# Will this change to a Trainium2 kernel pass its check?

The kernel runs 3 model parts in a row (pe, gru, lumina) on the 8 cores of one Trainium2 chip. It is written with Tile and Bass and kept as a source tree under src/, which a build step joins into one file. The check builds it, runs it in the instruction-level simulator with the race detector on, and compares the outputs with a reference. The source before the change passes.

## The change

~~~diff
--- a/src/lumina/attention.py
+++ b/src/lumina/attention.py
@@ -6,7 +6,6 @@
     nc, sb = k.nc, k.sb
     maxima, rows, probs, done = {}, {}, {}, {}
     turns[2].hold(k.pe)
-    k.pe.after(k.act, v)
     for h in range(HEADS):
         ps = sb.bank(BANKS_MAX[h])
         for t in range(TILES):
@@ -24,6 +23,7 @@
             inst = nc.tensor.matmul(ps[:, t * TOKENS : (t + 1) * TOKENS], lhsT=sb.l_ka[:, h, t * P : (t + 1) * P], rhs=sb.l_qa[:, h], start=True, stop=True)
         k.act.after(k.pe, k.pe.mark(inst))
         probs[h] = k.act.mark(nc.scalar.activation(out=sb.l_PT[:, h].rearrange("p t n -> p (t n)"), in_=ps, func=ACT.Exp, scale=SCALE))
+    k.pe.after(k.act, v)
     row(0)
     row(1)
     score(0)
--- a/src/lumina/plan.py
+++ b/src/lumina/plan.py
@@ -67,12 +67,4 @@
     ("l_y", V0 + 29696, (P, 12, 32), BF, "l_down", "end"),
     ("l_yn", V0 + 30464, (32, 1536), BF, "l_down", "end"),
 )
-AFTER_TRUNK = ("l_recv", "l_h2all", "l_rsall", "l_u", "l_bgu", "l_PT", "l_lnr", "l_rl", "l_m2", "l_send", "l_x2", "l_x2b", "l_c", "l_sq2", "l_rstd", "l_h2", "l_hid", "l_sg", "l_y", "l_yn", "g_yT")
-def trunk_use(rows):
-    return [row[0] for row in rows if row[0] not in AFTER_TRUNK]
-HEADS_USE = ("k_mats", "k_minus", "v_cols", "pe_x2", "pe_y0", "g_hT", "g_w_o", "g_b_o", "g_yT", "l_qa", "l_ka", "l_va", "l_m2", "l_PT", "l_lnr", "l_rl", "l_mix", "l_w_o", "l_send", "l_recv")
-END_USE = (
-    "k_mats", "k_eps", "v_cols", "w_dn_last", "pe_hid", "pe_x2", "pe_y0", "pe_y0n", "g_yT", "g_y1", "l_mod", "l_g2", "l_recv", "l_x2", "l_xT", "l_x2b", "l_c",
-    "l_sq2", "l_rstd", "l_h2", "l_h2all", "l_rsall", "l_w_gate", "l_w_up", "l_w_down", "l_sh2", "l_bgu", "l_u", "l_sg", "l_hid", "l_send", "l_y", "l_yn",
-)
 
--- a/src/schedule.py
+++ b/src/schedule.py
@@ -5,7 +5,7 @@
 from src.common.warm import warm
 from src.gru import layer as gru
 from src.gru.output import rows as rows_of
-from src.lumina import enter, fold, plan, project
+from src.lumina import enter, fold, project
 from src.lumina import layer as lumina
 from src.lumina import mlp as mlp_of_lumina
 from src.pe import layer as pe
@@ -17,7 +17,7 @@
     sb = k.sb
     y0, y0_last, y1 = Rows(k, "y0", 10, 768), Rows(k, "y0_last", 10, 256), Rows(k, "y1", 6, 768)
     y2 = [Rows(k, "y2a", 2, 768), Rows(k, "y2b", 2, 768)]
-    with passage(k, "trunk", plan.trunk_use(sb.rows), (), (y0, y1)):
+    with passage(k, "all", [row[0] for row in sb.rows], (y0, y1), (y0_last, *y2)):
         y, entry, angles = pe.run(k)
         angles.spread(k)
         ones, folded, y0_rows = enter.blank(k), fold.Fold(k), mlp.RowsOf(k, y, banks.of("rows0"))
@@ -41,25 +41,20 @@
         k.x.arrived(k.pool, "nall")
         wide_rows, narrow_rows = (0, sb.pe_y0n[:, 0, 0:768], (k.act, wide)), (8, sb.pe_y0n[0:32, 1, 0:768], (k.act, narrow))
         k.x.to_first([y0.pieces(k, wide_rows, narrow_rows), y1.pieces(k, (4, sb.g_y1[0:32, 1], (k.act, last)))])
-        for out in (y0, y1):
-            out.sent(k)
         turns, v = project.run(k, folded, angles.mark, ones, seventh.some)
-    early = gru.Early(k, g)
-    with passage(k, "heads", plan.HEADS_USE):
+        early, shifted = gru.Early(k, g), []
         lumina.weigh_heads(k, turns, v, early, lambda: mlp.output_chunk(k, y, 7, seventh.ps, seventh.mark))
-    shifted = []
-    sixth = mlp.LateChunk(k, 6, banks.of("down_late"), [(k.dve, k.dve.n)])
-    def send_early():
-        free = (k.act, k.act.n), (k.dve, k.dve.n)
-        mark = early.rows()
-        shifted.append(mlp_of_lumina.shift_columns(k, free))
-        sixth.some(16)
-        k.x.arrived(k.pool, "att1")
-        k.x.to_first([y1.pieces(k, (0, sb.g_y1[0:64, 0], mark))])
-    def send_rows(part, rows, *ready):
-        k.x.to_first([y2[part].pieces(k, (0, rows, *ready))])
-        y2[part].sent(k)
-    with passage(k, "end", plan.END_USE, (y0, y1), (y0_last, *y2)):
+        sixth = mlp.LateChunk(k, 6, banks.of("down_late"), [(k.dve, k.dve.n)])
+        def send_early():
+            free = (k.act, k.act.n), (k.dve, k.dve.n)
+            mark = early.rows()
+            shifted.append(mlp_of_lumina.shift_columns(k, free))
+            sixth.some(16)
+            k.x.arrived(k.pool, "att1")
+            k.x.to_first([y1.pieces(k, (0, sb.g_y1[0:64, 0], mark))])
+        def send_rows(part, rows, *ready):
+            k.x.to_first([y2[part].pieces(k, (0, rows, *ready))])
+            y2[part].sent(k)
         x2 = lumina.middle(k, x, send_early, sixth.some)
         mlp.output_chunk(k, y, 6, sixth.ps, sixth.mark)
         wide, narrow = mlp.late_rows(k, y, banks.of("rows0_late"))
~~~

## Review

No result has been printed yet. The change merges three passages into one in src/schedule.py and moves a wait of the tensor engine in src/lumina/attention.py. What does src/schedule.py do in full before the change, and what does it import for the passages?

~~~text
$ cat -n src/schedule.py | sed -n '1,80p'
1	from concourse import mybir
2	from src.common import banks, tables
3	from src.common.results import Rows
4	from src.common.sections import passage
5	from src.common.warm import warm
6	from src.gru import layer as gru
7	from src.gru.output import rows as rows_of
8	from src.lumina import enter, fold, plan, project
9	from src.lumina import layer as lumina
10	from src.lumina import mlp as mlp_of_lumina
11	from src.pe import layer as pe
12	from src.pe import mlp
13	def run(k):
14	    with k.tc.manual_schedule(engines={mybir.EngineType.SP}):
15	        stages(k)
16	def stages(k):
17	    sb = k.sb
18	    y0, y0_last, y1 = Rows(k, "y0", 10, 768), Rows(k, "y0_last", 10, 256), Rows(k, "y1", 6, 768)
19	    y2 = [Rows(k, "y2a", 2, 768), Rows(k, "y2b", 2, 768)]
20	    with passage(k, "trunk", plan.trunk_use(sb.rows), (), (y0, y1)):
21	        y, entry, angles = pe.run(k)
22	        angles.spread(k)
23	        ones, folded, y0_rows = enter.blank(k), fold.Fold(k), mlp.RowsOf(k, y, banks.of("rows0"))
24	        weights = lumina.Late(k)
25	        g, late = gru.run(k, entry, weights.beside, folded, angles.make)
26	        x, free = enter.norm_and_send(k, g, late, lambda: y0_rows.turn(range(3)))
27	        weights.behind()
28	        folded.scale()
29	        folded.weights()
30	        last = rows_of(k, sb.l_xT[:, 0:6], (k.dve, x), banks.of("rows1_late"), sb.g_y1[:, 1], k.act)
31	        y0_rows.turn(range(3, 6))
32	        wide, narrow = y0_rows.copy(slice(0, 768))
33	        for line, mark in free:
34	            k.pe.after(line, mark)
35	        project.seed(k, folded, (0,))
36	        seventh = mlp.LateChunk(k, 7, banks.of("down_last"), [(k.act, last)])
37	        seventh.some(20)
38	        k.pe.after(k.act, narrow)
39	        project.seed(k, folded, (1,))
40	        enter.blank_rows(k)
41	        k.x.arrived(k.pool, "nall")
42	        wide_rows, narrow_rows = (0, sb.pe_y0n[:, 0, 0:768], (k.act, wide)), (8, sb.pe_y0n[0:32, 1, 0:768], (k.act, narrow))
43	        k.x.to_first([y0.pieces(k, wide_rows, narrow_rows), y1.pieces(k, (4, sb.g_y1[0:32, 1], (k.act, last)))])
44	        for out in (y0, y1):
45	            out.sent(k)
46	        turns, v = project.run(k, folded, angles.mark, ones, seventh.some)
47	    early = gru.Early(k, g)
48	    with passage(k, "heads", plan.HEADS_USE):
49	        lumina.weigh_heads(k, turns, v, early, lambda: mlp.output_chunk(k, y, 7, seventh.ps, seventh.mark))
50	    shifted = []
51	    sixth = mlp.LateChunk(k, 6, banks.of("down_late"), [(k.dve, k.dve.n)])
52	    def send_early():
53	        free = (k.act, k.act.n), (k.dve, k.dve.n)
54	        mark = early.rows()
55	        shifted.append(mlp_of_lumina.shift_columns(k, free))
56	        sixth.some(16)
57	        k.x.arrived(k.pool, "att1")
58	        k.x.to_first([y1.pieces(k, (0, sb.g_y1[0:64, 0], mark))])
59	    def send_rows(part, rows, *ready):
60	        k.x.to_first([y2[part].pieces(k, (0, rows, *ready))])
61	        y2[part].sent(k)
62	    with passage(k, "end", plan.END_USE, (y0, y1), (y0_last, *y2)):
63	        x2 = lumina.middle(k, x, send_early, sixth.some)
64	        mlp.output_chunk(k, y, 6, sixth.ps, sixth.mark)
65	        wide, narrow = mlp.late_rows(k, y, banks.of("rows0_late"))
66	        warm(k, banks.of("warm_wo2"), 5)
67	        tables.use(k, tables.SILU)
68	        k.x.arrived(k.pool, "h2b")
69	        y0_last.spread(k, (0, sb.pe_y0n[:, 0, 768:1024], (k.act, wide)), (8, sb.pe_y0n[0:32, 1, 768:1024], (k.act, narrow)))
70	        for out in (y0, y1):
71	            out.arrived(k, k.sp)
72	        k.x.arrived(k.sp, "h2b")
73	        mlp_of_lumina.run(k, x2, shifted[0], (k.act, narrow), send_rows)
74	        y0_last.off(k, k.pool)
75	        k.x.departed(k.pool, k.x.so_far())
76	    y0.store(k, k.outs[0], slice(0, 768), (k.nc.sync,) * 2)
77	    y1.store(k, k.outs[1])
78	    with passage(k, "wide", (), (y0_last,)):
79	        y0_last.arrived(k, k.sp)
80	    y0_last.store(k, k.outs[0], slice(768, 1024))
~~~

The change moves k.pe.after(k.act, v) in src/lumina/attention.py from before the maxima to after them, before row(0). Which matmuls, banks and tiles stand on either side of that wait?

~~~text
$ cat -n src/lumina/attention.py | sed -n '1,80p'
1	from src.common import banks, softmax
2	from src.common.names import ACT, AXIS, P
3	from src.lumina.config import HEADS, SCALE, TILES, TOKENS
4	BANKS_MAX, BANKS_ROW, BANKS_SCORE, BANKS_OUT = (banks.of(n) for n in ("l_max", "l_row", "l_score", "l_out"))
5	def run(k, turns, v, beside, idle, spare):
6	    nc, sb = k.nc, k.sb
7	    maxima, rows, probs, done = {}, {}, {}, {}
8	    turns[2].hold(k.pe)
9	    k.pe.after(k.act, v)
10	    for h in range(HEADS):
11	        ps = sb.bank(BANKS_MAX[h])
12	        for t in range(TILES):
13	            inst = nc.tensor.matmul(ps[:, t * TOKENS : (t + 1) * TOKENS], lhsT=sb.l_qa[:, h, t * P : (t + 1) * P], rhs=sb.l_ka[:, h], start=True, stop=True)
14	        k.dve.after(k.pe, k.pe.mark(inst))
15	        maxima[h] = k.dve.mark(nc.vector.reduce_max(out=sb.l_m2[:, 2 * h : 2 * h + 2], in_=ps.rearrange("p (t n) -> p t n", t=TILES), axis=AXIS.X))
16	    ring = softmax.Pass(BANKS_ROW)
17	    def row(h):
18	        copier = (k.act, k.act, k.dve)[h]
19	        rows[h] = copier, softmax.max_rows(k, sb.l_m2[:, 2 * h : 2 * h + 2], maxima[h], TILES, ring, sb.l_qa[64:65, h], copier)
20	    def score(h):
21	        ps = sb.bank(BANKS_SCORE[h])
22	        k.pe.after(*rows[h])
23	        for t in range(TILES):
24	            inst = nc.tensor.matmul(ps[:, t * TOKENS : (t + 1) * TOKENS], lhsT=sb.l_ka[:, h, t * P : (t + 1) * P], rhs=sb.l_qa[:, h], start=True, stop=True)
25	        k.act.after(k.pe, k.pe.mark(inst))
26	        probs[h] = k.act.mark(nc.scalar.activation(out=sb.l_PT[:, h].rearrange("p t n -> p (t n)"), in_=ps, func=ACT.Exp, scale=SCALE))
27	    row(0)
28	    row(1)
29	    score(0)
30	    row(2)
31	    spare()
32	    spared = k.dve.n
33	    score(1)
34	    score(2)
35	    for h in range(HEADS):
36	        k.pe.after(k.dve, spared if h == HEADS - 1 else maxima[h])
37	        beside(h)
38	        for t in range(TILES):
39	            done[h] = softmax.value_unit(k, sb.bank(BANKS_OUT[h])[:, 0:TOKENS], sb.l_va[:, t, h], sb.l_PT[:, h, t], probs[h], t == 0, t == TILES - 1)
40	    idle()
41	    mixed = {}
42	    for group in ((0, 1), (2,)):
43	        slot = group[0] // 2
44	        for h in group:
45	            mine, sums = softmax.halves(h == 1)
46	            k.act.after(k.pe, done[h])
47	            inst = softmax.log(k, sb.l_lnr[mine, slot], sb.bank(BANKS_OUT[h])[sums, 0:TOKENS])
48	        k.act.chain(inst)
49	        rows = slice(0, 64 * len(group))
50	        k.dve.after(k.act, k.act.mark(softmax.inverse(k, sb.l_rl[rows, slot], sb.l_lnr[rows, slot])))
51	        for h in group:
52	            mine = softmax.halves(h == 1)[0]
53	            k.dve.after(k.pe, done[h])
54	            mixed[h] = k.dve.mark(nc.vector.tensor_mul(sb.l_mix[mine, h // 2], sb.bank(BANKS_OUT[h])[mine, 0:TOKENS], sb.l_rl[mine, slot]))
55	    return mixed
~~~

The maxima matmuls (line 13) read l_qa and l_ka after turns[2].hold and the wait on v; the printed lines of src/schedule.py have passages trunk, heads, end and wide. What does passage in src/common/sections.py do with uses, rows and sends?

~~~text
$ cat -n src/common/sections.py | sed -n '1,60p'
1	from contextlib import contextmanager
2	@contextmanager
3	def passage(k, name, uses, rows=(), sends=()):
4	    lines = (k.pe, k.act, k.dve, k.pool) if uses else ()
5	    done = {(r.got, 1): [r.buf[:, :, :]] for r in rows}
6	    if uses:
7	        fin = k.tc.alloc_semaphore(f"fin_{name}")
8	        done[fin, len(lines)] = k.sb.whole(uses)
9	        done |= {(r.out, 1): [r.buf[:, :, :]] for r in sends}
10	    with k.tc.tile_critical(name=name, done=done):
11	        yield
12	        for line in lines:
13	            line.after(line, line.n)
14	            line.e.nop().then_inc(fin, 1)
~~~

The wait on v at line 9 of src/lumina/attention.py stands before the maxima. Which engine makes v and the turns in src/lumina/project.py, and which banks do they read?

~~~text
$ cat -n src/lumina/project.py | sed -n '1,80p'
1	from src.common import banks, consts, norm, rope, vectors
2	from src.common.names import ACT, ALU, P
3	from src.lumina.config import EPS, TOKENS, XC
4	BANKS, BANKS_MEAN, BANKS_V = banks.of("pack"), banks.of("mean"), banks.of("l_v")
5	def packs(k):
6	    sb, low, high = k.sb, slice(0, 64), slice(64, 128)
7	    return (
8	        ("lumina_gq", [(low, sb.l_qa[0:64, 0], k.act), (high, sb.l_qa[0:64, 1], k.act)]),
9	        ("lumina_gqk", [(low, sb.l_qa[0:64, 2], k.act), (high, sb.l_ka[0:64, 0], k.act)]),
10	        ("lumina_gk", [(low, sb.l_ka[0:64, 1], k.act), (high, sb.l_ka[0:64, 2], k.dve)]),
11	    )
12	def seed(k, fold, tiles):
13	    for i in range(3) if 0 in tiles else ():
14	        fold.seed(k.sb.bank(BANKS[i])[:, 0:TOKENS], i * P, P, True)
15	    for t in tiles:
16	        fold.seed(k.sb.bank(BANKS_V[t])[:, 0:192], 384, 192, False)
17	def product(k, i, fold):
18	    nc, sb = k.nc, k.sb
19	    ps = sb.bank(BANKS[i])[:, 0:TOKENS]
20	    for c in range(XC):
21	        k.pe.after(k.dve, fold.folded[0, c])
22	        inst = nc.tensor.matmul(ps, lhsT=sb.l_w_qkv[:, c, i * P : (i + 1) * P], rhs=sb.l_nall[:, :, c], start=False, stop=(c == XC - 1), skip_group_check=True)
23	    raw = k.pe.mark(inst)
24	    k.act.after(k.pe, raw)
25	    return raw, k.act.mark(nc.scalar.activation(out=sb.l_sq[:, i], in_=ps, func=ACT.Square))
26	def head_norm(k, i, raw, square, gain):
27	    nc, sb = k.nc, k.sb
28	    ms = sb.bank(BANKS_MEAN[i % 2])[:, 0:TOKENS]
29	    k.pe.after(k.act, square)
30	    mean = k.pe.mark(nc.tensor.matmul(ms, lhsT=sb.k_head[:, :], rhs=sb.l_sq[:, i], start=True, stop=True))
31	    m = norm.root(k, BANKS_MEAN[i % 2], TOKENS, mean, 1, consts.eps(k, EPS), sb.l_ln[:, i], sb.l_rs[:, i])
32	    k.dve.after(k.pe, raw)
33	    k.dve.after(k.act, m)
34	    return k.dve.mark(nc.vector.scalar_tensor_tensor(out=sb.l_qg[:, i], in0=sb.bank(BANKS[i])[:, 0:TOKENS], scalar=vectors.col(k, gain), in1=sb.l_rs[:, i], op0=ALU.mult, op1=ALU.mult))
35	def values(k, fold, t):
36	    nc, sb = k.nc, k.sb
37	    ps = sb.bank(BANKS_V[t])[:, 0:192]
38	    for c in range(XC):
39	        k.pe.after(k.dve, fold.folded[1, c])
40	        for i in range(4):
41	            rows = ps[32 * i : 32 * i + 32]
42	            inst = nc.tensor.matmul(rows, lhsT=sb.l_nall[:, 4 * t + i, c], rhs=sb.l_w_qkv[:, c, 384:576], start=False, stop=(c == XC - 1), skip_group_check=True)
43	    return k.pe.mark(inst)
44	def keep_values(k, t, mark):
45	    nc, sb = k.nc, k.sb
46	    ps = sb.bank(BANKS_V[t])[:, 0:192]
47	    k.act.after(k.pe, mark)
48	    for head in range(3):
49	        at = 64 * (head % 2)
50	        inst = nc.scalar.copy(sb.l_va[:, t, head, at : at + 64], ps[:, 64 * head : 64 * head + 64])
51	    return k.act.mark(inst)
52	def turn(k, i, mark):
53	    return rope.add(k, mark, BANKS[i], TOKENS, k.sb.l_t1[:, i], k.sb.l_t2[:, i], packs(k)[i][1])
54	def angled(k, i, normed):
55	    sb = k.sb
56	    return rope.products(k, sb.l_qg[:, i], (k.dve, normed), sb.l_cosT[:, :], sb.l_sinT[:, :], sb.l_t1[:, i], sb.l_t2[:, i], None)
57	def run(k, fold, tables, ones, fill):
58	    gains = [gain for gain, _ in packs(k)]
59	    k.dve.after(k.act, tables)
60	    k.act.after(k.pool, ones)
61	    k.x.arrived(k.pe, "nall")
62	    raws, squares, marks, turns = {}, {}, {}, {}
63	    for i in range(2):
64	        raws[i], squares[i] = product(k, i, fold)
65	    marks[0] = angled(k, 0, head_norm(k, 0, raws[0], squares[0], gains[0]))
66	    raws[2], squares[2] = product(k, 2, fold)
67	    marks[1] = angled(k, 1, head_norm(k, 1, raws[1], squares[1], gains[1]))
68	    v0 = values(k, fold, 0)
69	    marks[2] = angled(k, 2, head_norm(k, 2, raws[2], squares[2], gains[2]))
70	    v1 = values(k, fold, 1)
71	    turns[0] = turn(k, 0, marks[0])
72	    turns[1] = turn(k, 1, marks[1])
73	    keep_values(k, 0, v0)
74	    fill(6)
75	    turns[2] = turn(k, 2, marks[2])
76	    fill(6)
77	    return turns, keep_values(k, 1, v1)
~~~

The attention unit takes its PSUM banks by name from src/common/banks.py. Which banks do l_max, l_row, l_score and l_out have, and which other names share them?

~~~text
$ cat -n src/common/banks.py | sed -n '1,80p'
1	from src.common.stages import STAGES
2	ROWS = (
3	    ("tile", (0, 1), "start", "qkv", ()),
4	    ("q", (2,), "start", "qkv", ()),
5	    ("k", (3,), "start", "qkv", ()),
6	    ("pair", (4, 5), "start", "qkv", ()),
7	    ("v", (6,), "start", "qkv", ()),
8	    ("spare", (7,), "start", "qkv", ()),
9	    ("max", (0, 1, 2), "att", "att", ()),
10	    ("max_first", (1, 2, 3, 4), "att", "att", ("max",)),
11	    ("score", (3, 4, 5), "att", "att", ("max_first",)),
12	    ("out", (6, 7), "att", "att", ()),
13	    ("own", (1, 2), "att", "att", ("max", "max_first")),
14	    ("wo0", (0,), "att", "att", ("max",)),
15	    ("norm0", (1, 2), "att", "att", ("max", "max_first", "own")),
16	    ("wo1", (0,), "wo", "wo", ()),
17	    ("norm1", (1, 2), "wo", "wo", ()),
18	    ("up0", (3, 4, 0, 1), "wo", "up", ("wo1", "norm1")),
19	    ("wo2", (5,), "wo", "wo", ()),
20	    ("norm2", (6, 7), "wo", "wo", ()),
21	    ("up", (2, 5, 6, 7), "up", "up", ()),
22	    ("down", (0, 1, 2, 3), "down", "down", ()),
23	    ("rows0", (4, 7), "gru_out", "gru_out", ()),
24	    ("gate_rx", (0, 1), "gru", "gru", ()),
25	    ("gate_z", (2, 3), "gru", "gru", ()),
26	    ("gate_h", (4,), "gru", "gru", ()),
27	    ("state", (5, 6), "down", "gru", ()),
28	    ("warm_gru", (7,), "gru", "gru", ()),
29	    ("shift", (7, 3), "gru", "gru", ("gate_z", "warm_gru")),
30	    ("angles", (1,), "gru", "gru", ("gate_rx",)),
31	    ("late", (1, 3), "gru", "gru_out", ("gate_rx", "gate_z", "shift", "angles")),
32	    ("norm_x", (0, 2), "gru_out", "l_in", ()),
33	    ("rows1_late", (5,), "gru_out", "l_in", ()),
34	    ("down_last", (5,), "l_in", "l_qkv", ("rows1_late",)),
35	    ("warm_in", (3,), "l_in", "l_in", ()),
36	    ("pack", (0, 1, 2), "l_qkv", "l_qkv", ()),
37	    ("mean", (3, 4), "l_qkv", "l_qkv", ()),
38	    ("l_v", (6, 7), "l_qkv", "l_qkv", ()),
39	    ("l_score", (0, 1, 2), "l_att", "l_att", ()),
40	    ("l_max", (3, 4, 6), "l_att", "l_att", ()),
41	    ("l_out", (3, 4, 5), "l_att", "l_att", ("l_max",)),
42	    ("l_row", (7, 2), "l_att", "l_att", ("l_score",)),
43	    ("warm_att", (7,), "l_att", "l_att", ("l_row",)),
44	    ("early", (7,), "l_att", "l_att", ("l_row", "warm_att")),
45	    ("part", (0, 1, 2, 6), "l_wo", "l_wo", ()),
46	    ("sum", (7, 0), "l_wo", "l_wo", ("part",)),
47	    ("rows1_early", (2,), "l_wo", "l_wo", ("part",)),
48	    ("l_norm", (3, 4), "l_wo", "l_wo", ()),
49	    ("down_late", (5,), "l_wo", "l_wo", ()),
50	    ("shift2", (6,), "l_wo", "l_wo", ("part",)),
51	    ("warm_wo2", (6,), "l_wo", "l_wo", ("part", "shift2")),
52	    ("rows0_late", (7,), "l_wo", "l_wo", ("sum",)),
53	    ("gate", (0, 2, 3, 5), "l_ff", "l_ff", ()),
54	    ("gated", (1, 6, 4, 7), "l_ff", "l_ff", ()),
55	    ("part2", (0, 1, 2, 6), "l_down", "l_down", ()),
56	    ("sum2", (3, 4), "l_down", "l_down", ()),
57	    ("rows2", (5, 7, 0, 1), "l_down", "l_down", ("part2",)),
58	)
59	def checked(rows):
60	    stage, table = STAGES.index, {}
61	    for i, (name, banks, first, last, _) in enumerate(rows):
62	        for other, others, a, b, _ in rows[:i]:
63	            meet = stage(first) <= stage(b) and stage(a) <= stage(last) and set(banks) & set(others)
64	            assert not meet or other in rows[i][4], (other, name)
65	        table[name] = banks
66	    return table
67	TABLE = checked(ROWS)
68	def of(name):
69	    banks = TABLE[name]
70	    return banks[0] if len(banks) == 1 else banks
~~~

The definition of lumina.weigh_heads and lumina.middle lies in src/lumina/layer.py by the import. What do they run?

~~~text
$ cat -n src/lumina/layer.py | sed -n '1,80p'
1	from src.lumina import attention, enter, load, output
2	def prefetch_early(k):
3	    for key, out, in_ in load.output_weights(k):
4	        k.stream.push(key, out, in_, [(k.pe, k.up_done[7])])
5	class Late:
6	    def __init__(self, k):
7	        self.k, self.free, self.loads = k, [(k.pe, k.down_done)], load.mlp_weights(k)
8	    def beside(self):
9	        for key, pieces in self.loads[:2]:
10	            self.k.stream.pieces(key, pieces, self.free, 4)
11	    def behind(self):
12	        self.k.x.off(self.k.sp, "nall")
13	        for key, pieces in self.loads[2:]:
14	            self.k.stream.pieces(key, pieces, self.free, 4)
15	class Angles:
16	    def __init__(self, k):
17	        self.batch, self.mark = enter.load_angles(k), None
18	    def spread(self, k):
19	        self.turn = enter.spread_angles(k, self.batch)
20	    def make(self):
21	        self.mark = self.turn()
22	def weigh_heads(k, turns, v, early, spare):
23	    mixed = attention.run(k, turns, v, early.seed, early.make, spare)
24	    early.keep()
25	    output.partials(k, mixed)
26	def middle(k, x, idle, fill):
27	    return output.finish(k, x, idle, fill)
~~~

src/lumina/layer.py shows that weigh_heads runs attention, early.keep and output.partials, and it hands partials and finish to src/lumina/output.py. Which tiles do they write and read over the old boundary from heads to end, and after which marks on which engine?

~~~text
$ cat -n src/lumina/output.py | sed -n '1,80p'
1	from src.common import banks, consts, norm
2	from src.common.names import P
3	from src.common.warm import warm
4	from src.lumina import mod, reduce
5	from src.lumina.config import EPS, GATE_A, KC, OWN, PARTS, TOKENS, WIDTH
6	BANKS, BANKS_SUM, BANKS_NORM, BANK_SPARE = (banks.of(n) for n in ("part", "sum", "l_norm", "warm_wo2"))
7	def partials(k, mixed):
8	    nc, sb = k.nc, k.sb
9	    spreads, banks_of = [], lambda m: sb.bank(BANKS[m % 4])[:, 0:TOKENS]
10	    for i in range(2):
11	        k.stream.wait(k.pe, f"l_w_o{i}")
12	    def product(m, chunk):
13	        if m >= 4 and chunk == 0:
14	            k.pe.after(*spreads[m - 4])
15	        for h in ((0, 1), (2,))[chunk]:
16	            k.pe.after(k.dve, mixed[h])
17	        w = sb.l_w_o[:, chunk, m * P : (m + 1) * P]
18	        return nc.tensor.matmul(banks_of(m), lhsT=w, rhs=sb.l_mix[:, chunk], start=chunk == 0, stop=chunk == 1)
19	    for m in range(4):
20	        product(m, 0)
21	    for m in range(KC):
22	        if m >= 4:
23	            product(m, 0)
24	        mark = k.pe.mark(product(m, 1))
25	        spreads.append(reduce.spread(k, m, banks_of(m), mark))
26	        reduce.send(k, "att", spreads, "nall")
27	def finish(k, x_mark, idle, fill):
28	    nc, sb = k.nc, k.sb
29	    idle()
30	    parts = []
31	    k.dve.after(k.dve, x_mark)
32	    for part, chunks in enumerate(PARTS):
33	        x2 = sb.l_x2[:, chunks]
34	        reduce.gated(k, "att", part, BANKS_SUM[part], GATE_A, x2)
35	        rounded = k.dve.mark(nc.vector.tensor_add(sb.l_x2b[:, chunks], x2, sb.l_xT[:, chunks]))
36	        x2_mark = k.dve.mark(nc.vector.tensor_add(x2, x2, sb.l_xT[:, chunks]))
37	        parts += [(sb.l_x2b[:, m], k.dve, rounded) for m in range(chunks.start, chunks.stop)]
38	    total = norm.sums(k, parts, BANKS_NORM[0], OWN)
39	    def gather(part, mark):
40	        chunks = PARTS[part]
41	        k.pool.after(k.dve, mark)
42	        k.x.gather(f"h2{'ab'[part]}", sb.l_h2all[:, :, chunks].rearrange("p r c t -> p r (c t)"), sb.l_h2[:, chunks].rearrange("p c t -> p (c t)"), (k.pool, "att1"))
43	    steps = norm.split_norm(
44	        k, x2_mark, sb.l_x2[:, :, :], total, sb.l_c[:, :, :], sb.l_sq2[:, :, :], sb.l_rstd[:, 1], sb.l_rstd[:, 0], KC, OWN, WIDTH,
45	        consts.eps(k, EPS), BANKS_NORM, sb.l_h2[:, :, :], sb.l_g2[:, :], PARTS, gather,
46	    )
47	    next(steps)
48	    warm(k, BANK_SPARE, 3)
49	    k.pool.after(k.act, norm.finish(steps))
50	    k.x.gather("root", sb.l_rsall[:, :, :], sb.l_rstd[:, 0])
51	    fill()
52	    return x2_mark
~~~

The maxima now run before the wait on v, behind turns[2].hold. What does hold wait for in the class that rope.add returns?

~~~text
$ grep -rnE . src/common/rope.py
1:from src.common.names import P
2:class Tables:
3:    def __init__(self, wide, bank):
4:        self.wide, self.bank, self.turned, self.copied = wide, bank, 0, 0
5:    def spread(self, k, jobs, parts=range(4)):
6:        nc, copies = k.nc, [(i, h) for i in range(len(jobs)) for h in range(2)]
7:        k.pool.after(k.pe, self.turned)
8:        for i, h in (copies[part] for part in parts):
9:            angles = jobs[i][0]
10:            n = angles.shape[1]
11:            src = angles.unsqueeze(3).broadcast_to([P, n, 32, 2])
12:            spread = k.pool.mark(nc.gpsimd.tensor_copy(self.wide[:, 4 * i : 4 * i + n, h], src))
13:        return lambda: self.turn(k, jobs, spread)
14:    def turn(self, k, jobs, spread):
15:        nc, sb = k.nc, k.sb
16:        k.pe.after(k.pool, spread)
17:        k.pe.after(k.act, self.copied)
18:        ps = sb.bank_bf(self.bank)
19:        for i, (angles, _) in enumerate(jobs):
20:            for t in range(angles.shape[1]):
21:                src = self.wide[:, 4 * i + t].rearrange("p h i two -> p (h i two)")
22:                inst = nc.tensor.transpose(ps[:, (4 * i + t) * P : (4 * i + t + 1) * P], src, sb.k_ident[:, :])
23:        self.turned = k.pe.mark(inst)
24:        k.act.after(k.pe, self.turned)
25:        for i, (angles, out) in enumerate(jobs):
26:            cols = ps[:, 4 * i * P : (4 * i + angles.shape[1]) * P]
27:            self.copied = k.act.mark(nc.scalar.copy(out, cols.rearrange("p (t c b) -> p t c b", c=8, b=16)))
28:        return self.copied
29:class Turn:
30:    def __init__(self, raw, turned, read):
31:        self.raw, self.turned, self.read = raw, turned, read
32:    def hold(self, line):
33:        for pair in self.read:
34:            line.after(*pair)
35:def products(k, raw, raw_mark, cos, sin, t1, t2, free):
36:    k.dve.after(*raw_mark)
37:    k.dve.after(k.pe, free)
38:    k.nc.vector.tensor_mul(t1, raw, cos)
39:    return k.dve.mark(k.nc.vector.tensor_mul(t2, raw, sin))
40:def add(k, mark, bank, n, t1, t2, outs):
(50 lines in all)
~~~

Bank 2 serves part and rows1_early. Which code of src/gru/layer.py makes Early, keep and rows?

~~~text
$ grep -rnE 'class Early|def (keep|make|rows|seed)|rows1_early|of\("early"\)|g_yT|g_y1' src/gru
src/gru/output.py:8:    def seed(self, parts=(0, 1)):
src/gru/output.py:36:def rows(k, x, mark, bank, out, line):
src/gru/layer.py:26:    def seed():
src/gru/layer.py:36:class Early:
src/gru/layer.py:38:        self.k, self.g, self.part = k, g, output.Output(k, 0, 2, (banks.of("early"),))
src/gru/layer.py:39:    def seed(self, i):
src/gru/layer.py:41:    def make(self):
src/gru/layer.py:43:    def keep(self):
src/gru/layer.py:46:        self.kept = k.act.mark(k.nc.scalar.copy(k.sb.g_yT[:, :, :], self.part.banks[0]))
src/gru/layer.py:47:    def rows(self):
src/gru/layer.py:49:        return k.act, output.rows(k, k.sb.g_yT[:, :, :], (k.act, self.kept), banks.of("rows1_early"), k.sb.g_y1[:, 0], k.act)
src/gru/state.py:14:def keep_turned(k, g, s, marks):
src/gru/state.py:45:def keep(k, g, s):
src/gru/plan.py:23:    ("g_y1", W_DN + 16384, (P, 2, 768), BF, "gru", "l_wo"),
src/gru/plan.py:24:    ("g_yT", A0 + 17664, (P, 6, 64), BF, "gru", "l_wo"),
~~~

src/lumina/output.py lines 24 to 26 read the part banks through reduce.spread. Which engines read the banks, and which marks does spread use?

~~~text
$ cat -n src/lumina/reduce.py | sed -n '1,60p'
1	from src.common.names import P
2	from src.lumina import mod
3	from src.lumina.config import OWN, PARTS
4	def count(part):
5	    return PARTS[part].stop - PARTS[part].start
6	def spread(k, m, ps, mark):
7	    dst, src = k.sb.l_send[:, :, m], ps.rearrange("p (s t) -> p s t", t=OWN)
8	    line, copy = ((k.act, k.nc.scalar.copy), (k.dve, k.nc.vector.tensor_copy))[m % 2]
9	    line.after(k.pe, mark)
10	    k.x.departed(line, k.send_free)
11	    return line, line.mark(copy(dst, src))
12	def send(k, key, spreads, behind):
13	    for i, chunks in enumerate(PARTS):
14	        if len(spreads) == chunks.stop:
15	            for line, mark in spreads[-2:]:
16	                k.pool.after(line, mark)
17	            dst = k.sb.l_recv[:, :, :].rearrange("p r (m t) -> p r m t", t=OWN)[:, :, chunks].rearrange("p r m t -> p r (m t)")
18	            k.x.scatter(f"{key}{i}", dst, k.sb.l_send[:, :, chunks].rearrange("p s m t -> p s (m t)"), (k.pool, behind))
19	def total(k, key, part, bank):
20	    cols, n = slice(PARTS[part].start * OWN, PARTS[part].stop * OWN), count(part) * OWN
21	    ps = k.sb.bank(bank)[:, 0:n]
22	    k.x.arrived(k.pe, f"{key}{part}")
23	    for r in range(8):
24	        inst = k.nc.tensor.matmul(ps, lhsT=k.sb.k_ident[:, :], rhs=k.sb.l_recv[:, r, cols], start=(r == 0), stop=(r == 7))
25	    return ps.rearrange("p (m t) -> p m t", t=OWN), k.pe.mark(inst)
26	def gated(k, key, part, bank, which, out):
27	    sums, mark = total(k, key, part, bank)
28	    gate = mod.vector(k, which, PARTS[part].start, count(part)).unsqueeze(2).broadcast_to([P, count(part), OWN])
29	    k.dve.after(k.pe, mark)
30	    return k.dve.chain(k.nc.vector.tensor_mul(out, sums, gate))
~~~

The pattern output of src/common/rope.py stopped at line 40. What does add store in the read list that turns[2].hold waits on, and does it cover the ACT count after the copy from bank 6?

~~~text
$ cat -n src/common/rope.py | sed -n '40,50p'
40	def add(k, mark, bank, n, t1, t2, outs):
41	    nc, sb = k.nc, k.sb
42	    ps = sb.bank(bank)[:, 0:n]
43	    k.pe.after(k.dve, mark)
44	    nc.tensor.matmul(ps, lhsT=sb.k_ident[:, :], rhs=t1, start=True, stop=False)
45	    turned = k.pe.mark(nc.tensor.matmul(ps, lhsT=sb.k_turn[:, :], rhs=t2, start=False, stop=True))
46	    read = []
47	    for rows, dst, line in outs:
48	        line.after(k.pe, turned)
49	        read.append((line, line.mark((nc.scalar.copy if line is k.act else nc.vector.tensor_copy)(dst, ps[rows]))))
50	    return Turn(mark, turned, read)
~~~

rope.add marks each copy, so turns[2] holds an ACT count after that of bank 6. Spread of m=10 reads bank 2 on ACT (10 % 4 = 2). Early.rows is called at line 54 of src/schedule.py and goes to rows in src/gru/output.py, line 36. Does rows wait for anything besides the mark kept?

~~~text
$ cat -n src/gru/output.py | sed -n '36,43p'
36	def rows(k, x, mark, bank, out, line):
37	    n = x.shape[2]
38	    ps = k.sb.bank_bf(bank)[0:n, 0 : KC * P]
39	    k.pe.after(*mark)
40	    for m in range(KC):
41	        inst = k.nc.tensor.transpose(ps[:, m * P : (m + 1) * P], x[:, m], k.sb.k_ident[:, :])
42	    line.after(k.pe, k.pe.mark(inst))
43	    return line.mark((k.nc.scalar.copy if line is k.act else k.nc.vector.tensor_copy)(out[0:n], ps))
~~~

The printed lines show that early.rows waits for kept, which is counted before the partials. Whether LateChunk makes PE wait stays open; its free mark at src/schedule.py line 51 is a DVE count, not an ACT count. Does the check report bank 2 as a data race between PE and ACT?

## Verdict

1. The change merges trunk, heads and end into one section, drops the two inner fin counts, and moves the PE wait on v behind the maxima.
2. Moved wait: the third maxima bank is 6, which keep_values(0) reads on ACT. turns[2].hold waits for a later ACT count (src/common/rope.py line 49), so this is closed. Bank 7, read by keep_values(1), is first rewritten by row(0), behind the moved wait: closed.
3. Bank 2, which weighs most: the partial of m=10 uses BANKS[10 % 4], bank 2, and reduce.spread copies it on ACT. PE waits for spreads[m - 4], so its last ACT wait there is spreads[6].
4. early.rows then transposes into rows1_early, also bank 2, after waiting for kept, an ACT count made before the partials.
5. Before, heads closed with fin_heads, which ACT raised after its last spread. Now nothing read makes PE wait for spread 10 before early.rows. LateChunk was not read, but its free mark is a DVE count.
6. PE overwrites bank 2 unordered with the ACT read: data race.

Forecast: data race.

## The check

~~~text
tile_stack_pe_gru_lumina.py: 47 modules, 2419 lines
E   concourse.bass_interp.WorkerRaceCondition: Worker process crashed during simulation: 1 (exit code 1), 2 (exit code 1), 3 (exit code 1), 4 (exit code 1), 5 (exit code 1), 6 (exit code 1), 7 (exit code 1), 8 (exit code 1)
E   Worker 1 raised bass_rust.RaceCondition: Single-core race (core 0)
E   READ(timed_kernel/l_mix_221) without proper synchronization with prior op WRITE(timed_kernel/l_mix_221) which is Pool instruction #84, but this READ is only synchronized with Pool instructions through #82.
E   Prior Instruction I-4219 :  PL Memset wait:S[line_pool]>=61 out=[dt.bfloat16@timed_kernel/l_mix_221_set+33024:[[512, 64], [1, 256]]] mode=Const constant=0  update:S[line_pool]++1 layer=timed_kernel
E   Current Instruction I-5253 :  PE Matmult wait:S[line_dve]>=212 out=[dt.float32@psum_banks_set:[[4096, 128], [1, 256]]] in=[dt.bfloat16@timed_kernel/l_mix_221_set+256:[[512, 128], [1, 256]], dt.bfloat16@timed_kernel/l_w_o_176_set+1536:[[3072, 128], [1, 128]]] start_tensor_calc=False stop_tensor_calc=True tile_size=(128, 128) tile_position=(0, 0)  update:S[line_pe]++1 layer=timed_kernel
E   Prior WRITE AP: PhysicalAccessPattern(ap=[[512, 64], [1, 256]], offset=33024, dtype=dt.bfloat16, dynamic_ap_info=None, memref='timed_kernel/l_mix_221', memsetref='timed_kernel/l_mix_221_set', shape_register=None, bass_ap=None)
E   Current READ AP: PhysicalAccessPattern(ap=[[512, 128], [1, 256]], offset=256, dtype=dt.bfloat16, dynamic_ap_info=None, memref='timed_kernel/l_mix_221', memsetref='timed_kernel/l_mix_221_set', shape_register=None, bass_ap=None)
E   Shadow view of prior WRITE:2162
E   Shadow view of current READ:2433
E   Prior Instruction Traceback:
E     File "test_sim_stack_pe_gru_lumina.py", line 1161, in test_tile_stack_pe_gru_lumina
E       _rtest()
E     File "test_sim_stack_pe_gru_lumina.py", line 867, in test_tile_stack_pe_gru_lumina
E       _ret = tile_stack_pe_gru_lumina_kernel(tc, ins, outs)
E     File "src/main.py:35, in tile_stack_pe_gru_lumina_kernel
E       schedule__run(k)
E     File "src/schedule.py:15, in schedule__run
E       schedule__stages(k)
E     File "src/schedule.py:40, in schedule__stages
E       lumina_enter__blank_rows(k)
E     File "src/lumina/enter.py:46, in lumina_enter__blank_rows
E       k.pool.mark(k.nc.gpsimd.memset(k.sb.l_mix[64:128, 1], 0.0))
E   Current Instruction Traceback:
E     File "test_sim_stack_pe_gru_lumina.py", line 1161, in test_tile_stack_pe_gru_lumina
E       _rtest()
E     File "test_sim_stack_pe_gru_lumina.py", line 867, in test_tile_stack_pe_gru_lumina
E       _ret = tile_stack_pe_gru_lumina_kernel(tc, ins, outs)
E     File "src/main.py:35, in tile_stack_pe_gru_lumina_kernel
E       schedule__run(k)
E     File "src/schedule.py:15, in schedule__run
E       schedule__stages(k)
E     File "src/schedule.py:46, in schedule__stages
E       lumina_layer__weigh_heads(k, turns, v, early, lambda: pe_mlp__output_chunk(k, y, 7, seventh.ps, seventh.mark))
E     File "src/lumina/layer.py:25, in lumina_layer__weigh_heads
E       lumina_output__partials(k, mixed)
E     File "src/lumina/output.py:24, in lumina_output__partials
E       mark = k.pe.mark(product(m, 1))
E     File "src/lumina/output.py:18, in product
E       return nc.tensor.matmul(banks_of(m), lhsT=w, rhs=sb.l_mix[:, chunk], start=chunk == 0, stop=chunk == 1)
E   caused by RuntimeError: in instruction I-5253: OpDebugInfo(OpDebugInfoData { op_name: None, tensorizer_id: None, filename: Some("tile_stack_pe_gru_lumina.py"), lineno: Some(1214), bass_funcname: Some("lumina_output__partials.<locals>.product"), kernel_name: Some("test_tile_stack_pe_gru_lumina:timed_kernel"), 
E   (The other workers' errors are in this exception's `raised`, and on stderr.)
1 failed
~~~

## Finding the cause

The run reports that the read of l_mix at src/lumina/output.py line 18 is not ordered after the Pool memset at src/lumina/enter.py line 46, a hazard the review missed. What does enter.py return from blank_rows, and which other Pool writes does it make?

~~~text
$ cat -n src/lumina/enter.py | sed -n '1,75p'
1	from src.common import banks, consts, norm, rope
2	from src.common.lines import Batch
3	from src.common.names import ACT, ALU, P
4	from src.lumina import load
5	from src.lumina.config import EPS, GRU_WIDTH, OWN, XC
6	BANK_ANGLES, BANKS_NORM = banks.of("angles"), banks.of("norm_x")
7	def norm_and_send(k, g, late, idle):
8	    nc, sb = k.nc, k.sb
9	    parts, n = [], OWN
10	    for i in range(2):
11	        chunks = slice(3 * i, 3 * i + 3)
12	        k.dve.after(k.pe, late.add(g, i))
13	        x = k.dve.mark(nc.vector.tensor_copy(sb.l_xT[:, chunks], late.banks[i]))
14	        parts += [(sb.l_xT[:, c], k.dve, x) for c in range(3 * i, 3 * i + 3)]
15	    row = lambda ap: ap.unsqueeze(1).broadcast_to([P, XC, n])
16	    k.dve.after(k.pe, norm.sums(k, parts, BANKS_NORM[0], n))
17	    k.dve.after(k.dve, x)
18	    idle()
19	    mean = row(sb.bank(BANKS_NORM[0])[:, 0:n])
20	    centred = k.dve.mark(nc.vector.scalar_tensor_tensor(out=sb.l_cx[:, :, :], in0=mean, scalar=-1.0 / GRU_WIDTH, in1=sb.l_xT[:, 0:XC], op0=ALU.mult, op1=ALU.add))
21	    k.act.after(k.dve, centred)
22	    squared = k.act.mark(nc.scalar.activation(out=sb.l_sqx[:, :, :], in_=sb.l_cx[:, :, :], func=ACT.Square))
23	    total = norm.sums(k, [(sb.l_sqx[:, c], k.act, squared) for c in range(XC)], BANKS_NORM[1], n)
24	    root = norm.root(k, BANKS_NORM[1], n, total, GRU_WIDTH, consts.eps(k, EPS), sb.l_rx[:, 1], sb.l_rx[:, 0])
25	    k.dve.after(k.act, root)
26	    k.dve.after(k.dve, centred)
27	    normed = k.dve.mark(nc.vector.tensor_mul(sb.l_nT[:, :, :], sb.l_cx[:, :, :], row(sb.l_rx[:, 0])))
28	    k.pool.after(k.dve, normed)
29	    k.pool.after(k.pool, k.pool.n)
30	    k.pool.after(k.dve, x)
31	    k.pool.mark(nc.gpsimd.tensor_copy(sb.l_xT[:, XC:], sb.l_xT[:, 0:XC]))
32	    k.x.gather("nall", sb.l_nall[:, :, :, :].rearrange("p r c t -> p r (c t)"), sb.l_nT[:, :, :].rearrange("p c t -> p (c t)"), (k.pool, "mod"), apart=True)
33	    return x, ((k.act, root), (k.dve, normed))
34	def load_angles(k):
35	    batch = Batch(k.tc, "l_angles")
36	    load.angles(k, batch)
37	    return batch
38	def spread_angles(k, batch):
39	    sb = k.sb
40	    batch.done(k.pool)
41	    k.pool.after(k.pe, k.down_done)
42	    angles = rope.Tables(sb.l_angx, BANK_ANGLES)
43	    return angles.spread(k, [(sb.l_angn[:, i], out[:, :].rearrange("p (c s b) -> p s c b", s=2, b=16)) for i, out in enumerate((sb.l_cosT, sb.l_sinT))])
44	def blank_rows(k):
45	    k.pool.after(k.pool, k.pool.n)
46	    k.pool.mark(k.nc.gpsimd.memset(k.sb.l_mix[64:128, 1], 0.0))
47	def blank(k):
48	    nc, sb = k.nc, k.sb
49	    k.pool.after(k.pe, k.down_done)
50	    k.pool.after(k.pool, k.pool.n)
51	    nc.gpsimd.memset(sb.l_qa[64:128, :, :], 0.0)
52	    k.pool.chain(nc.gpsimd.memset(sb.l_ka[64:128, :, :], 1.0))
53	    k.pool.chain(nc.gpsimd.memset(sb.l_va[:, :, :, :], 1.0))
54	    return k.pool.mark(nc.gpsimd.memset(sb.l_w_o[64:128, 1], 0.0))
~~~

The run stopped at l_mix, so its output does not show whether bank 2 is ordered between ACT and PE. What do LateChunk and late_rows in src/pe/mlp.py wait for?

~~~text
$ cat -n src/pe/mlp.py | sed -n '60,139p'
60	    y = {}
61	    k.dve.after(k.pool, k.x2_moved)
62	    for m in range(NOW):
63	        ps = sb.bank(BANKS_DOWN[m % 4])[:, 0:OWN]
64	        k.pe.after(k.act, act[HC // 2])
65	        k.pe.after(k.dve, y.get(m - 4))
66	        for j in range(HC):
67	            if m == 0:
68	                k.pe.after(k.act, act[j])
69	                if j % 4 == 0:
70	                    k.stream.wait(k.pe, f"w_dn{j // 4}")
71	            inst = nc.tensor.matmul(ps, lhsT=sb.w_dn[:, j, m * P : (m + 1) * P], rhs=sb.pe_hid[:, j], start=(j == 0), stop=(j == HC - 1))
72	        output_chunk(k, y, m, ps, k.pe.mark(inst))
73	        follow(m, y[m])
74	    k.down_done = k.pe.n
75	    return y
76	class LateChunk:
77	    def __init__(self, k, m, bank, free=()):
78	        self.k, self.free, self.next = k, free, 0
79	        self.ps, self.cols = k.sb.bank(bank)[:, 0:OWN], slice((m - NOW) * P, (m - NOW + 1) * P)
80	    def some(self, count=HC):
81	        k = self.k
82	        if not self.next:
83	            k.stream.wait(k.pe, "w_dn_last")
84	            for pair in self.free:
85	                k.pe.after(*pair)
86	        for j in range(self.next, min(self.next + count, HC)):
87	            inst = k.nc.tensor.matmul(self.ps, lhsT=k.sb.w_dn_last[:, j, self.cols], rhs=k.sb.pe_hid[:, j], start=(j == 0), stop=(j == HC - 1), skip_group_check=True)
88	        self.next += count
89	        if self.next >= HC:
90	            self.mark = k.pe.mark(inst)
91	class RowsOf:
92	    def __init__(self, k, y, banks):
93	        self.k, self.y = k, y
94	        self.a, self.b = k.sb.bank_bf(banks[0]), k.sb.bank_bf(banks[1])[0:32]
95	    def turn(self, chunks):
96	        k, sb = self.k, self.k.sb
97	        for m in chunks:
98	            k.pe.after(k.dve, self.y[m])
99	            k.nc.tensor.transpose(self.a[:, m * P : (m + 1) * P], sb.pe_y0[:, m, 0:P], sb.k_ident[:, :])
100	            inst = k.nc.tensor.transpose(self.b[:, m * P : (m + 1) * P], sb.pe_y0[:, m, P:OWN], sb.k_ident[:, :])
101	        self.turned = k.pe.mark(inst)
102	    def copy(self, cols):
103	        k, sb = self.k, self.k.sb
104	        k.act.after(k.pe, self.turned)
105	        wide = k.act.mark(k.nc.scalar.copy(sb.pe_y0n[:, 0, cols], self.a[:, cols]))
106	        return wide, k.act.mark(k.nc.scalar.copy(sb.pe_y0n[0:32, 1, cols], self.b[:, cols]))
107	def late_rows(k, y, bank):
108	    nc, sb, n = k.nc, k.sb, (KC - NOW) * P
109	    a, b, cols = sb.bank_bf(bank)[:, 0:n], sb.bank_bf(bank)[0:32, n : 2 * n], slice(NOW * P, KC * P)
110	    for m in range(NOW, KC):
111	        k.pe.after(k.dve, y[m])
112	        at = slice((m - NOW) * P, (m - NOW + 1) * P)
113	        nc.tensor.transpose(a[:, at], sb.pe_y0[:, m, 0:P], sb.k_ident[:, :])
114	        inst = nc.tensor.transpose(b[:, at], sb.pe_y0[:, m, P:OWN], sb.k_ident[:, :])
115	    k.act.after(k.pe, k.pe.mark(inst))
116	    wide = k.act.mark(nc.scalar.copy(sb.pe_y0n[:, 0, cols], a))
117	    return wide, k.act.mark(nc.scalar.copy(sb.pe_y0n[0:32, 1, cols], b))
~~~

The first error is a Pool write that a later engine reads without a wait. Which writes of Pool and which waits on the Pool line stand in src/?

~~~text
$ grep -rnE 'k\.pool\.(mark|chain)|after\(k\.pool|\(k\.pool,|gpsimd\.(memset|tensor|iota|affine)' src
src/pe/first.py:11:    k.pool.after(k.pool, k.pool.n)
src/pe/first.py:12:    return k.pool.chain(k.nc.gpsimd.memset(part, value))
src/pe/first.py:61:        self.p.silu = mod.condition(k, (k.pool, k.cols))
src/pe/first.py:153:        k.pe.after(k.pool, k.cols)
src/pe/norm.py:20:    k.pool.chain(nc.gpsimd.tensor_scalar_add(rs, sb.v_mv[:, slot, 1:2], EPS))
src/pe/norm.py:21:    s.roots[t] = k.pool.mark(consts.inverse_root(k, rs, 1))
src/pe/norm.py:24:    k.dve.after(k.pool, s.roots[t])
src/pe/output.py:21:            k.dve.after(k.pool, k.cols)
src/pe/layer.py:42:        k.sp.after(k.pool, k.pool.mark(nc.gpsimd.memset(sb.pe_xo[:, 1], 0.0)))
src/pe/mlp.py:50:    k.x2_moved = k.pool.mark(k.nc.gpsimd.tensor_add(k.sb.pe_x2[:, :, cols], k.sb.pe_x2e[:, :, cols], bias))
src/pe/mlp.py:61:    k.dve.after(k.pool, k.x2_moved)
src/pe/attention.py:109:    k.pe.after(k.pool, p.blank)
src/gru/layer.py:10:            k.stream.pieces(key, parts, [(k.pe, mark), (k.pool, k.x2_moved), (k.dve, k.x2_read)])
src/gru/state.py:28:    k.act.after(k.pool, blank)
src/gru/state.py:29:    k.dve.after(k.pool, blank)
src/gru/state.py:32:    return k.pool.chain(k.nc.gpsimd.memset(k.sb.g_hT[:, :, :, :], 0.0))
src/schedule.py:41:        k.x.arrived(k.pool, "nall")
src/schedule.py:53:            k.x.arrived(k.pool, "att1")
src/schedule.py:63:        k.x.arrived(k.pool, "h2b")
src/schedule.py:70:        k.x.departed(k.pool, k.x.so_far())
src/common/norm.py:43:        self.gained = k.pool.chain(nc.gpsimd.tensor_mul(self.c, self.c, self.wide(gain)))
src/common/norm.py:49:        k.dve.after(k.pool, self.gained)
src/common/consts.py:26:    nc.gpsimd.memset(sb.k_neghalf[:, :], -0.5)
src/common/consts.py:27:    nc.gpsimd.memset(sb.k_32th[:, :], 1 / 32)
src/common/consts.py:29:        inst = nc.gpsimd.memset(sb.k_eps[:, i : i + 1], eps)
src/common/consts.py:30:    k.pool.chain(inst)
src/common/consts.py:35:    return k.nc.gpsimd.tensor_tensor(out=x, in0=x, in1=k.sb.k_neghalf[0:rows, :].broadcast_to([rows, n]), op=ALU.pow)
src/common/rope.py:12:            spread = k.pool.mark(nc.gpsimd.tensor_copy(self.wide[:, 4 * i : 4 * i + n, h], src))
src/common/rope.py:16:        k.pe.after(k.pool, spread)
src/common/vectors.py:56:    nc.gpsimd.tensor_mul(sb.v_bols[:, :], col(k, "pe_b_o", 0, 8), col(k, "pe_ls_a", 0, 8))
src/common/vectors.py:57:    return k.pool.chain(nc.gpsimd.tensor_mul(sb.v_bdls[:, :], col(k, "pe_b_down", 0, 8), col(k, "pe_ls_m", 0, 8)))
src/lumina/reduce.py:18:            k.x.scatter(f"{key}{i}", dst, k.sb.l_send[:, :, chunks].rearrange("p s m t -> p s (m t)"), (k.pool, behind))
src/lumina/output.py:42:        k.x.gather(f"h2{'ab'[part]}", sb.l_h2all[:, :, chunks].rearrange("p r c t -> p r (c t)"), sb.l_h2[:, chunks].rearrange("p c t -> p (c t)"), (k.pool, "att1"))
src/lumina/project.py:60:    k.act.after(k.pool, ones)
src/lumina/mod.py:14:    k.pool.chain(nc.gpsimd.tensor_mul(sb.l_c0[:, :], sb.l_th[:, :], cond))
src/lumina/mod.py:15:    k.pool.chain(nc.gpsimd.tensor_add(sb.l_c0[:, :], sb.l_c0[:, :], cond))
src/lumina/mod.py:16:    return k.pool.mark(nc.gpsimd.tensor_scalar_mul(sb.l_silu[:, :], sb.l_c0[:, :], 0.5))
src/lumina/mod.py:19:    k.pe.after(k.pool, silu)
src/lumina/enter.py:29:    k.pool.after(k.pool, k.pool.n)
src/lumina/enter.py:31:    k.pool.mark(nc.gpsimd.tensor_copy(sb.l_xT[:, XC:], sb.l_xT[:, 0:XC]))
(48 lines in all)
~~~

The printed passage end runs into lumina.middle and mlp_of_lumina.run. What does src/lumina/mlp.py write and read, and with which waits, now that no entry of the passage end stands before it?

~~~text
$ cat -n src/lumina/mlp.py | sed -n '1,80p'
1	from src.common import banks
2	from src.common.names import ACT, ALU, P
3	from src.lumina import mod, reduce
4	from src.lumina.config import GATE_M, HC, KC, PARTS, TOKENS
5	BANKS_GATE, BANKS_UP, BANKS_DOWN, BANKS_SUM, BANKS_ROWS, BANK_SHIFT = (banks.of(n) for n in ("gate", "gated", "part2", "sum2", "rows2", "shift2"))
6	AHEAD = 3
7	def shift_columns(k, free):
8	    nc, sb, ps = k.nc, k.sb, k.sb.bank(BANK_SHIFT)[:, 0 : 2 * HC]
9	    for pair in (*free, (k.dve, k.gains)):
10	        k.pe.after(*pair)
11	    for i, (key, w) in enumerate((("l_gate", sb.l_w_gate), ("l_up", sb.l_w_up))):
12	        for i_half in range(2):
13	            k.stream.wait(k.pe, f"{key}{i_half}")
14	        for j in range(HC):
15	            for c in range(KC):
16	                out = ps[:, HC * i + j : HC * i + j + 1]
17	                inst = nc.tensor.matmul(out, lhsT=w[:, c, j * P : (j + 1) * P], rhs=sb.l_sh2[:, c : c + 1], start=(c == 0), stop=(c == KC - 1))
18	    k.dve.after(k.pe, k.pe.mark(inst))
19	    return k.dve.mark(nc.vector.tensor_copy(sb.l_bgu[:, :], ps))
20	def hidden(k, shifted, past):
21	    nc, sb = k.nc, k.sb
22	    hid, half = {}, PARTS[0].stop
23	    root = sb.l_rsall[:, :, :].rearrange("p r t -> p (r t)")
24	    k.act.after(k.dve, shifted)
25	    k.dve.after(k.dve, shifted)
26	    def products(w, ps, j, chunks):
27	        for c in chunks:
28	            inst = nc.tensor.matmul(ps, lhsT=w[:, c, j * P : (j + 1) * P], rhs=sb.l_h2all[:, :, c], start=(c == 0), stop=(c == KC - 1), skip_group_check=True)
29	        return inst
30	    pairs = [(j, *(sb.bank(banks_of[j])[:, 0:TOKENS] for banks_of in (BANKS_GATE, BANKS_UP))) for j in range(HC)]
31	    k.x.arrived(k.pe, "h2a")
32	    for j, gate, up in pairs:
33	        products(sb.l_w_gate, gate, j, range(half))
34	        if j == HC // 2:
35	            k.pe.after(*past)
36	        products(sb.l_w_up, up, j, range(half))
37	    k.x.arrived(k.pe, "h2b")
38	    k.x.arrived(k.dve, "root")
39	    for j, gate, up in pairs:
40	        sg, u = sb.l_sg[:, j % 2], sb.l_u[:, j % 2]
41	        k.dve.after(k.pe, k.pe.mark(products(sb.l_w_gate, gate, j, range(half, KC))))
42	        k.dve.after(k.dve, hid.get(j - 2))
43	        k.act.after(k.dve, k.dve.mark(nc.vector.tensor_mul(sg, gate, root)))
44	        silu = k.act.mark(nc.scalar.activation(out=sg, in_=sg, func=ACT.Silu, bias=sb.l_bgu[:, j : j + 1], scale=1.0))
45	        k.dve.after(k.pe, k.pe.mark(products(sb.l_w_up, up, j, range(half, KC))))
46	        k.dve.chain(nc.vector.tensor_mul(u, up, root))
47	        k.dve.after(k.act, silu)
48	        bias = sb.l_bgu[:, HC + j : HC + j + 1]
49	        hid[j] = k.dve.mark(nc.vector.scalar_tensor_tensor(out=sb.l_hid[:, j], in0=u, scalar=bias, in1=sg, op0=ALU.add, op1=ALU.mult))
50	    return hid
51	def run(k, x2_mark, shifted, past, follow):
52	    nc, sb = k.nc, k.sb
53	    hid = hidden(k, shifted, past)
54	    k.send_free = k.x.so_far()
55	    k.stream.wait(k.pe, "l_down")
56	    spreads = []
57	    def product(m, j):
58	        k.pe.after(k.dve, hid[j])
59	        w, out = sb.l_w_down[:, j, m * P : (m + 1) * P], sb.bank(BANKS_DOWN[m % 4])[:, 0:TOKENS]
60	        return nc.tensor.matmul(out, lhsT=w, rhs=sb.l_hid[:, j], start=(j == 0), stop=(j == HC - 1))
61	    for m in range(AHEAD):
62	        for j in range(HC - 1):
63	            product(m, j)
64	    for m in range(KC):
65	        ps = sb.bank(BANKS_DOWN[m % 4])[:, 0:TOKENS]
66	        if m >= 4:
67	            k.pe.after(*spreads[m - 4])
68	        for j in range(HC - 1 if m < AHEAD else 0, HC):
69	            inst = product(m, j)
70	        spreads.append(reduce.spread(k, m, ps, k.pe.mark(inst)))
71	        reduce.send(k, "ff", spreads, "h2b")
72	    k.dve.after(k.dve, x2_mark)
73	    for spread in spreads[8:10]:
74	        k.pe.after(*spread)
75	    for half, chunks in enumerate(PARTS):
76	        follow(half, sb.l_yn[:, P * chunks.start : P * chunks.stop], *output(k, half, chunks))
77	def output(k, half, chunks):
78	    nc, sb, marks = k.nc, k.sb, []
79	    sums, mark = reduce.total(k, "ff", half, BANKS_SUM[half])
80	    k.dve.after(k.pe, mark)
~~~

LateChunk waits in some, after early.rows, so it does not guard bank 2; src/lumina/enter.py shows, among other Pool writes, those to l_xT and l_mix. Where does src/lumina/mod.py write what gated and shift_columns read, and who marks it?

~~~text
$ cat -n src/lumina/mod.py | sed -n '1,75p'
1	from src.common import vectors
2	from src.common.names import ACT, P
3	from src.lumina.config import GAIN_A, GAIN_M, KC, SHIFT_A, SHIFT_M
4	AT = 400
5	def vector(k, which, c=0, count=1):
6	    at = KC * which + c
7	    return k.sb.l_mod[:, :, :].rearrange("p r j -> p (r j)")[:, at : at + count]
8	def condition(k, cols):
9	    nc, sb = k.nc, k.sb
10	    cond = vectors.col(k, "lumina_cond", 0, KC)
11	    k.act.after(k.act, k.act.n)
12	    k.pool.after(*cols)
13	    k.pool.after(k.act, k.act.mark(nc.scalar.activation(out=sb.l_th[:, :], in_=cond, func=ACT.Tanh, scale=0.5)))
14	    k.pool.chain(nc.gpsimd.tensor_mul(sb.l_c0[:, :], sb.l_th[:, :], cond))
15	    k.pool.chain(nc.gpsimd.tensor_add(sb.l_c0[:, :], sb.l_c0[:, :], cond))
16	    return k.pool.mark(nc.gpsimd.tensor_scalar_mul(sb.l_silu[:, :], sb.l_c0[:, :], 0.5))
17	def columns(k, silu, blocks, bank):
18	    nc, sb = k.nc, k.sb
19	    k.pe.after(k.pool, silu)
20	    for i in range(3):
21	        k.stream.wait(k.pe, f"l_mod{i}")
22	    for j in blocks:
23	        for c in range(KC):
24	            out, w = sb.bank(bank)[:, AT + j : AT + j + 1], sb.l_w_mod[:, c, j * P : (j + 1) * P]
25	            inst = nc.tensor.matmul(out, lhsT=w, rhs=sb.l_silu[:, c : c + 1], start=(c == 0), stop=(c == KC - 1), skip_group_check=True)
26	    return k.pe.mark(inst)
27	def keep(k, blocks, bank, mark):
28	    cols, n = slice(blocks.start, blocks.stop), len(blocks)
29	    k.dve.after(k.pe, mark)
30	    ps = k.sb.bank(bank)[:, AT + blocks.start : AT + blocks.stop]
31	    return k.dve.mark(k.nc.vector.tensor_add(k.sb.l_modown[:, cols], ps, vectors.col(k, "lumina_b_mod", blocks.start, n)))
32	def send(k, read, past):
33	    for line, m in (*past, (k.dve, read)):
34	        k.pool.after(line, m)
35	    k.x.gather("mod", k.sb.l_mod[:, :, :], k.sb.l_modown[:, :])
36	def gains(k):
37	    nc, sb = k.nc, k.sb
38	    k.x.arrived(k.dve, "mod")
39	    nc.vector.tensor_copy(sb.l_sh[:, :], vector(k, SHIFT_A, 0, KC))
40	    nc.vector.tensor_copy(sb.l_sh2[:, :], vector(k, SHIFT_M, 0, KC))
41	    nc.vector.tensor_scalar_add(sb.l_g1[:, :], vector(k, GAIN_A, 0, KC), 1.0)
42	    return k.dve.mark(nc.vector.tensor_scalar_add(sb.l_g2[:, :], vector(k, GAIN_M, 0, KC), 1.0))
~~~

The grep showed a Pool chain at line 43 of src/common/norm.py and a DVE wait at line 49. In what order does split_norm write its tiles?

~~~text
$ cat -n src/common/norm.py | sed -n '1,80p'
1	from src.common.names import ACT, ALU, P
2	def sums(k, parts, bank, n):
3	    for i, part in enumerate(parts):
4	        mark = sum_part(k, part, bank, n, i == 0, i == len(parts) - 1)
5	    return mark
6	def sum_part(k, part, bank, n, first, last):
7	    rows, line, mark = part
8	    k.pe.after(line, mark)
9	    inst = k.nc.tensor.matmul(k.sb.bank(bank)[:, 0:n], lhsT=k.sb.k_ones[:, :], rhs=rows, start=first, stop=last)
10	    return k.pe.mark(inst) if last else 0
11	def root(k, bank, n, mark, width, eps, ln, rstd):
12	    nc = k.nc
13	    k.act.after(k.pe, mark)
14	    m = k.act.mark(nc.scalar.activation(out=ln, in_=k.sb.bank(bank)[:, 0:n], func=ACT.Ln, scale=1.0 / width, bias=eps))
15	    k.act.after(k.act, m)
16	    m = k.act.mark(nc.scalar.activation(out=rstd, in_=ln, func=ACT.Exp, scale=-0.5))
17	    return m
18	def finish(steps):
19	    while True:
20	        try:
21	            next(steps)
22	        except StopIteration as end:
23	            return end.value
24	class Stepwise:
25	    def __init__(self, k, line, x, xb, c, sq, rs, width, eps, banks):
26	        self.k, self.line, self.x, self.xb, self.c, self.sq, self.rs = k, line, x, xb, c, sq, rs
27	        self.width, self.eps, self.banks, self.chunks, self.n = width, eps, banks, x.shape[1], x.shape[2]
28	    def row(self, ap):
29	        return ap.unsqueeze(1).broadcast_to([P, self.chunks, self.n])
30	    def wide(self, column):
31	        return column.unsqueeze(2).broadcast_to([P, self.chunks, self.n])
32	    def sums(self, x_mark, ready, gain):
33	        k, nc = self.k, self.k.nc
34	        total = sums(k, [(self.xb[:, i], *ready) for i in range(self.chunks)], self.banks[0], self.n)
35	        k.dve.after(k.pe, total)
36	        k.dve.after(k.dve, x_mark)
37	        mean = self.row(k.sb.bank(self.banks[0])[:, 0 : self.n])
38	        self.centred = k.dve.mark(nc.vector.scalar_tensor_tensor(out=self.c, in0=mean, scalar=-1.0 / self.width, in1=self.x, op0=ALU.mult, op1=ALU.add))
39	        self.line.after(k.dve, self.centred)
40	        inst = nc.vector.tensor_mul(self.sq, self.c, self.c) if self.line is k.dve else nc.scalar.activation(out=self.sq, in_=self.c, func=ACT.Square)
41	        self.squared = self.line.mark(inst)
42	        k.pool.after(self.line, self.squared)
43	        self.gained = k.pool.chain(nc.gpsimd.tensor_mul(self.c, self.c, self.wide(gain)))
44	    def root(self):
45	        total = sums(self.k, [(self.sq[:, i], self.line, self.squared) for i in range(self.chunks)], self.banks[1], self.n)
46	        self.rooted = root(self.k, self.banks[1], self.n, total, self.width, self.eps, self.rs[:, 1], self.rs[:, 0])
47	    def finish(self, out, bias):
48	        k, nc = self.k, self.k.nc
49	        k.dve.after(k.pool, self.gained)
50	        k.dve.after(k.act, self.rooted)
51	        k.dve.chain(nc.vector.tensor_mul(self.c, self.c, self.row(self.rs[:, 0])))
52	        return k.dve.mark(nc.vector.tensor_add(out, self.c, self.wide(bias)))
53	def split_norm(k, x_mark, x, total, c, sq, ln, rstd, chunks, n, width, eps, banks, out, gain, parts, follow):
54	    nc = k.nc
55	    k.dve.after(k.pe, total)
56	    k.dve.after(k.dve, x_mark)
57	    mean = k.sb.bank(banks[0])[:, 0:n].unsqueeze(1).broadcast_to([P, chunks, n])
58	    centred = k.dve.chain(nc.vector.scalar_tensor_tensor(out=c, in0=mean, scalar=-1.0 / width, in1=x, op0=ALU.mult, op1=ALU.add))
59	    k.act.after(k.dve, centred)
60	    squared = k.act.mark(nc.scalar.activation(out=sq, in_=c, func=ACT.Square))
61	    for i, part in enumerate(parts):
62	        wide = gain[:, part].unsqueeze(2).broadcast_to([P, part.stop - part.start, n])
63	        follow(i, k.dve.mark(nc.vector.tensor_mul(out[:, part], c[:, part], wide)))
64	    yield
65	    return root(k, banks[1], n, sums(k, [(sq[:, i], k.act, squared) for i in range(chunks)], banks[1], n), width, eps, ln, rstd)
~~~

In src/pe/mlp.py late_rows reads pe_y0 and LateChunk reads pe_hid over the old boundaries. What does output_chunk, above line 60, read and mark?

~~~text
$ cat -n src/pe/mlp.py | sed -n '40,60p'
40	        k.act.after(k.pe, k.pe.mark(inst))
41	        act[j] = k.act.mark(gelu(k, j, slice(FIRST, OWN), ps))
42	        if early:
43	            take_early()
44	        if j % 4 == 3:
45	            k.up_done[j // 4] = k.pe.n
46	    return act
47	def move_residual(k, mark, cols):
48	    k.pool.after(k.dve, mark)
49	    bias = k.sb.v_bdls[:, :].unsqueeze(2).broadcast_to([P, KC, cols.stop - cols.start])
50	    k.x2_moved = k.pool.mark(k.nc.gpsimd.tensor_add(k.sb.pe_x2[:, :, cols], k.sb.pe_x2e[:, :, cols], bias))
51	def output_chunk(k, y, m, ps, mark):
52	    k.dve.after(k.pe, mark)
53	    y[m] = k.dve.mark(
54	        k.nc.vector.scalar_tensor_tensor(
55	            out=k.sb.pe_y0[:, m], in0=ps, scalar=vectors.col(k, "pe_ls_m", m), in1=k.sb.pe_x2[:, m], op0=ALU.mult, op1=ALU.add
56	        )
57	    )
58	def down(k, act, follow):
59	    nc, sb = k.nc, k.sb
60	    y = {}
~~~

In src/lumina/mod.py gains marks the last of its DVE writes; gated chains its DVE write before l_x2b is written. The missing waits found are PE on Pool for l_mix and PE on ACT for bank 2. Do two waits cure the change?

The message names a PE read of l_mix (src/lumina/output.py line 18) against the Pool memset of l_mix[64:128, 1] (src/lumina/enter.py line 46). blank_rows marks the memset on the Pool line, but nothing read makes PE wait for that count before the partials; project.run makes ACT wait for ones, an earlier Pool count. Before the change, trunk listed l_mix under fin_trunk, which Pool raised after its last count, and the PE read stood in the later section heads. Merging the passages in src/schedule.py dropped that edge. The same merge dropped fin_heads and the edge between heads and end: early.rows rewrites bank 2 after waiting for kept, while ACT copies the partial of m=10 from bank 2.

~~~diff
--- a/src/lumina/output.py
+++ b/src/lumina/output.py
@@ -7,6 +7,7 @@
 def partials(k, mixed):
     nc, sb = k.nc, k.sb
     spreads, banks_of = [], lambda m: sb.bank(BANKS[m % 4])[:, 0:TOKENS]
+    k.pe.after(k.pool, k.pool.n)
     for i in range(2):
         k.stream.wait(k.pe, f"l_w_o{i}")
     def product(m, chunk):
--- a/src/schedule.py
+++ b/src/schedule.py
@@ -47,6 +47,7 @@
         sixth = mlp.LateChunk(k, 6, banks.of("down_late"), [(k.dve, k.dve.n)])
         def send_early():
             free = (k.act, k.act.n), (k.dve, k.dve.n)
+            k.pe.after(*free[0])
             mark = early.rows()
             shifted.append(mlp_of_lumina.shift_columns(k, free))
             sixth.some(16)
~~~

The check likely passes. PE waits for the Pool count of the memset before the partials, and DVE reaches l_xT behind later PE marks, so both Pool writes are ordered. PE waits for the last ACT spread before it rewrites bank 2. Both counts are raised by work that does not wait for these PE instructions, so no deadlock is likely.

~~~text
tile_stack_pe_gru_lumina.py: 47 modules, 2421 lines
Relative error of output 0 in the simulator: 2.944e-03
Relative error of output 1 in the simulator: 4.072e-03
Relative error of output 2 in the simulator: 4.547e-03
1 passed
~~~

The fix was run again with one part left out at a time (lines of the changed kernel):
- src/lumina/output.py:10: needed; without it: E   concourse.bass_interp.WorkerRaceCondition: Worker process crashed during simulation: 1 (exit code 1), 2 (exit code 1), 3 (exit code 1), 4 (exit code 1), 5 (exit code 1), 6 (exit code 1), 7 (exit c
- src/schedule.py:50: needed; without it: E   concourse.bass_interp.WorkerRaceCondition: Worker process crashed during simulation: 1 (exit code 1), 2 (exit code 1), 3 (exit code 1), 4 (exit code 1), 5 (exit code 1), 6 (exit code 1), 7 (exit c

## Why

Merging trunk, heads and end in src/schedule.py put the Pool memset of l_mix (src/lumina/enter.py line 46) and the PE read of it (src/lumina/output.py line 18) into one section, with no PE wait for that Pool count; the race detector reported this pair. With a PE wait on the Pool count in partials and one on the ACT count before early.rows, the check passed. Leaving out either brought back a WorkerRaceCondition, but neither shortened output names its accesses; that the second wait orders ACT's copy of bank 2 for m=10 before PE's rewrite is inferred from the source.

In these runs the PE read of l_mix raced with the Pool memset when both stood in one section without a PE wait; it held across the old section edge and with that wait.

Read before the verdict: src/schedule.py:1-80, src/lumina/attention.py:1-80, src/common/sections.py:1-60, src/lumina/project.py:1-80, src/common/banks.py:1-80, src/lumina/layer.py:1-80, src/lumina/output.py:1-80, src/lumina/reduce.py:1-60, src/common/rope.py:40-50, src/gru/output.py:36-43.
